# Will this change to a Trainium2 kernel pass its check?

The kernel runs 3 model parts in a row (commandr, nemotron, minicpmd) on the 8 cores of one Trainium2 chip. It is written with Tile and Bass and kept as a source tree under src/, which a build step joins into one file. The check builds it, runs it in the instruction-level simulator with the race detector on, and compares the outputs with a reference. The source before the change passes.

## The change

~~~diff
--- a/src/commandr/layer.py
+++ b/src/commandr/layer.py
@@ -50,15 +50,17 @@
         pass
     buffers.make_out(k, b)
     b.yT = k.arena.get("c.yT", [P, OWN, TOKENS], BF)
-def hand_over(k, b, own, x_next, mean, filler):
-    groups = out.first_half(k, b, (0, 1, 2, 3))
+def hand_over(k, b, own, x_next, norm, filler):
+    groups = out.first_half(k, b, (1, 2, 3))
     filler.add(out.rest(k, b, (4, 5)))
     def finish(j, r):
         ps = handover.fold(k, 6 + j % 2, b.recv[j], [b.xT[:, j, 0:HALF]])
         k.nc.scalar.copy(out=own[:, j, :], in_=ps[:])
+        r.gather(x_next[:, :, j, :], own[:, j, :])
         k.nc.gpsimd.tensor_copy(out=b.yT[:, j, 0:HALF], in_=own[:, j, :])
-        r.gather(x_next[:, :, j, :], own[:, j, :])
-    with Round(k, [t[:] for t in b.recv] + [x_next[:]], 6) as r:
+        norm.add(own[:, j, :])
+    mine, everyone = norm.rows_buffers()
+    with Round(k, [t[:] for t in b.recv] + [x_next[:], everyone], 7) as r:
         for j, jobs in enumerate(groups):
             for _, begin, end in jobs:
                 begin()
@@ -67,11 +69,11 @@
             r.scatter(b.recv[j][:], b.part0[j][:])
             if j == 1:
                 finish(0, r)
-        filler.fill(2)
+        filler.fill(3)
         finish(1, r)
         filler.fill(4)
         finish(2, r)
-        mean.add([x_next[:, c, j, :] for j in range(2) for c in range(8)])
+        norm.rows()
+        r.gather_rows(everyone, mine)
         filler.fill(6)
-        mean.add([x_next[:, c, 2, :] for c in range(8)])
 
--- a/src/common/consts.py
+++ b/src/common/consts.py
@@ -11,6 +11,8 @@
     def more(self):
         self.ones = self.k.arena.get("k.ones", [P, P], BF)
         self.k.nc.gpsimd.memset(self.ones[:], 1.0)
+        self.ones32 = self.k.arena.get("k.ones32", [P, P], F32)
+        self.k.nc.gpsimd.memset(self.ones32[:], 1.0)
         self.mask = self.causal()
     def column(self, value):
         if value not in self.columns:
--- a/src/common/exchange.py
+++ b/src/common/exchange.py
@@ -16,6 +16,8 @@
         return self.cc.wait_inc(sem, inc, acquire=[dst])
     def gather(self, dst, src):
         return self._send(dst, src, repeat="R p f -> S p R f")
+    def gather_rows(self, dst, src):
+        return self._send(dst, src, repeat="R p f -> S (R p) f")
     def scatter(self, dst, src):
         return self._send(dst, src, rearrange="R p S f -> S p R f")
 
--- a/src/common/norms.py
+++ b/src/common/norms.py
@@ -1,4 +1,4 @@
-from src.common.hw import ACT, ALU, BF, F32, P
+from src.common.hw import ACT, ALU, CORES, F32, P
 def row_stats(k, name, parts, eps):
     nc = k.nc
     chunk = nc.vector.BN_STATS_FMAX
@@ -26,39 +26,44 @@
     k.nc.scalar.activation(out=out, in_=total, func=ACT.Ln, scale=1.0 / width, bias=bias)
     k.nc.scalar.activation(out=out, in_=out, func=ACT.Exp, scale=-0.5)
 class ColumnNorm:
-    def __init__(self, k, tiles, n, banks, tmp):
-        self.k, self.tiles, self.n, self.left = k, tiles, n, tiles
-        self.mean_bank, self.var_bank = banks
-        self.mean, self.rstd = tmp
-        self.total = k.arena.bank("mean", [P, n], F32, self.mean_bank)
-    def add(self, parts):
-        for part in parts:
-            first, self.left = self.left == self.tiles, self.left - 1
-            self.k.nc.tensor.matmul(self.total[:], lhsT=self.k.consts.ones[:], rhs=part, start=first, stop=self.left == 0)
-    def center(self, x, squares, out, width, eps, groups):
-        nc, n = self.k.nc, self.n
-        total = self.k.arena.bank("var", [P, n], F32, self.var_bank)
-        nc.vector.tensor_scalar(out=self.mean, in0=self.total[:], scalar1=1.0 / width, scalar2=None, op0=ALU.mult)
-        for i, g in enumerate(groups):
-            wide, sq = [P, g.stop - g.start, n], squares[i % 2]
-            nc.vector.tensor_tensor(out=out[:, g, :], in0=x[:, g, :], in1=self.mean.unsqueeze(1).to_broadcast(wide), op=ALU.subtract)
-            nc.scalar.activation(out=sq[:], in_=out[:, g, :], func=ACT.Square)
-            yield
-            for t in range(wide[1]):
-                tile = g.start + t
-                self.k.nc.tensor.matmul(total[:], lhsT=self.k.consts.ones[:], rhs=sq[:, t, :], start=tile == 0, stop=tile == self.tiles - 1)
-        power(self.k, self.rstd, total[:], width, eps)
-    def scale(self, out, gain, bias, groups):
-        nc, n = self.k.nc, self.n
-        for g in groups:
-            wide = [P, g.stop - g.start, n]
-            nc.vector.tensor_tensor(out=out[:, g, :], in0=out[:, g, :], in1=self.rstd.unsqueeze(1).to_broadcast(wide), op=ALU.mult)
-            for t in range(g.start, g.stop):
-                part, by, plus = out[:, t, :], gain[:, t : t + 1], bias[:, t : t + 1]
-                if t % 2:
-                    nc.scalar.activation(out=part, in_=part, func=ACT.Identity, scale=by, bias=plus)
-                else:
-                    nc.vector.tensor_scalar(out=part, in0=part, scalar1=by, scalar2=plus, op0=ALU.mult, op1=ALU.add)
+    def __init__(self, k, name, tiles, n, bank):
+        self.k, self.name, self.tiles, self.n, self.done = k, name, tiles, n, 0
+        self.sums = k.arena.bank("sums", [P, 2, n], F32, bank)
+    def add(self, part):
+        k, i = self.k, self.done
+        self.done += 1
+        last = self.done == self.tiles
+        sq = k.arena.get(f"{self.name}.sq", [P, self.n], F32, part=i * self.n * 4)
+        k.nc.scalar.activation(out=sq[:], in_=part, func=ACT.Square)
+        k.nc.tensor.matmul(self.sums[:, 0, :], lhsT=k.consts.ones[:], rhs=part, start=i == 0, stop=False, skip_group_check=True)
+        k.nc.tensor.matmul(self.sums[:, 1, :], lhsT=k.consts.ones32[:], rhs=sq[:], start=False, stop=last, skip_group_check=True)
+    def rows_buffers(self):
+        self.mine = self.k.arena.get(f"{self.name}.mine", [1, 2, self.n], F32)
+        self.all = self.k.arena.get(f"{self.name}.all", [CORES, 2 * self.n], F32)
+        return self.mine[:].rearrange("p a n -> p (a n)"), self.all[:]
+    def rows(self):
+        self.k.nc.vector.tensor_copy(out=self.mine[:], in_=self.sums[0:1, :, :])
+    def finish(self, bank, mean, rstd, width, eps):
+        k, nc = self.k, self.k.nc
+        total = k.arena.bank("stats", [P, 2, self.n], F32, bank)
+        nc.tensor.matmul(total[:].rearrange("p a n -> p (a n)"), lhsT=k.consts.ones32[0:CORES, :], rhs=self.all[:], start=True, stop=True)
+        nc.vector.tensor_scalar(out=mean, in0=total[:, 0, :], scalar1=1.0 / width, scalar2=None, op0=ALU.mult)
+        nc.vector.tensor_tensor(out=rstd, in0=mean, in1=mean, op=ALU.mult)
+        nc.vector.scalar_tensor_tensor(out=rstd, in0=total[:, 1, :], scalar=1.0 / width, in1=rstd, op0=ALU.mult, op1=ALU.subtract)
+        power(k, rstd, rstd, 1, eps)
+def column_scale(k, x, out, mean, rstd, gain, bias, groups):
+    nc = k.nc
+    n = x.shape[2]
+    for g in groups:
+        wide = [P, g.stop - g.start, n]
+        nc.vector.tensor_tensor(out=out[:, g, :], in0=x[:, g, :], in1=mean.unsqueeze(1).to_broadcast(wide), op=ALU.subtract)
+        nc.vector.tensor_tensor(out=out[:, g, :], in0=out[:, g, :], in1=rstd.unsqueeze(1).to_broadcast(wide), op=ALU.mult)
+        for t in range(g.start, g.stop):
+            part, by, plus = out[:, t, :], gain[:, t : t + 1], bias[:, t : t + 1]
+            if t % 2:
+                nc.scalar.activation(out=part, in_=part, func=ACT.Identity, scale=by, bias=plus)
+            else:
+                nc.vector.tensor_scalar(out=part, in0=part, scalar1=by, scalar2=plus, op0=ALU.mult, op1=ALU.add)
 def column_rms_norm(k, x, work, out, rstd, gain, width, eps, bank):
     _, tiles, n = x.shape
     k.nc.scalar.activation(out=work, in_=x, func=ACT.Square)
--- a/src/common/plan.py
+++ b/src/common/plan.py
@@ -11,5 +11,6 @@
     [(f"k.{name}", 2 * P, "start", "end") for name in ("ident", "ones", "mask", "crot", "nrot", "mrot")]
     + [("k.columns", 32 * 4, "start", "end")],
 )
+SHARED["k.ones32"] = (int(11.5 * KB), 4 * P, "start", "end")
 SHARED["ring"] = (RING * KB, (TOP - RING) * KB, "start", "end")
 
--- a/src/nemotron/layer.py
+++ b/src/nemotron/layer.py
@@ -5,9 +5,8 @@
 from src.common.hw import ALU, BF, CORES, F32, P
 from src.common.vectors import Vectors
 from src.nemotron import attention, mlp, qkv
-from src.nemotron.plan import GROUP
 from src.nemotron.config import D, EPS, HEADS, KT, LATE, NEXT, OWN, TOKENS, TT, UT
-GROUPS = [slice(i, i + GROUP) for i in range(0, KT, GROUP)]
+GROUPS = [slice(i, i + 3) for i in range(0, KT, 3)]
 def spread(tile):
     return [tile[:, 0:32], tile[:, 32:64]]
 def constants(k):
@@ -18,16 +17,15 @@
 def turn_constants(k, b, bank):
     b.columns = b.vectors.turn(bank)
     b.cos, b.sin = b.angles.turn(bank)
-def column_norm(k, banks):
-    return norms.ColumnNorm(k, KT, TOKENS, banks, [k.arena.get(f"n.{v}", [P, TOKENS], F32)[:] for v in ("mean", "rstd")])
-def normalize(k, b, x, norm, which, fill):
+def column_norm(k, bank):
+    return norms.ColumnNorm(k, "n", OWN, TOKENS, bank)
+def normalize(k, b, x, norm, which, bank, fill):
     b.h = k.arena.get({"a": "n.h", "m": "n.h2"}[which], [P, KT, TOKENS], BF)
-    squares = [k.arena.get(f"n.sq{i}", [P, GROUP, TOKENS], BF) for i in range(2)]
+    mean, rstd = (k.arena.get(f"n.{v}", [P, TOKENS], F32)[:] for v in ("mean", "rstd"))
+    norm.finish(bank, mean, rstd, D, EPS)
+    fill(2)
     view = x[:].rearrange("p r j t -> p (r j) t")
-    for _ in norm.center(view, squares, b.h, D, EPS, GROUPS):
-        fill(1)
-    fill(1)
-    norm.scale(b.h, b.columns[f"g_{which}"], b.columns[f"b_{which}"], GROUPS)
+    norms.column_scale(k, view, b.h, mean, rstd, b.columns[f"g_{which}"], b.columns[f"b_{which}"], GROUPS)
 def attend(k, b, fill):
     get = k.arena.get
     b.qraw = get("n.qraw", [P, HEADS, TOKENS], BF)
@@ -35,6 +33,7 @@
     b.qT = get("n.qT", [P, HEADS, TOKENS], BF)
     b.kT = get("n.kT", [P, TOKENS], BF)
     b.v = get("n.v", [P, TT, P], BF)
+    b.vraw = get("n.vraw", [P, TOKENS], BF)
     b.pA = get("n.pA", [P, HEADS, P], BF)
     b.pB = get("n.pB", [P, HEADS, TOKENS], BF)
     b.pTA = get("n.pTA", [P, HEADS, TOKENS], BF)
@@ -46,9 +45,10 @@
     qkv.project(k, b, (0, 1, 2))
     fill(2)
     qkv.rotate(k, b, (3, 6, 7))
+    qkv.turn_values(k, b, 2)
     fill(2)
     attention.run(k, b, ((0, 2), (6, 7), 0), lambda: fill(4))
-def middle(k, b, mean, fill):
+def middle(k, b, norm, fill):
     get = k.arena.get
     b.part = [get(f"n.part{j}", [P, CORES, TOKENS], BF) for j in range(OWN)]
     recv = [get(f"n.recv{j}", [P, CORES, TOKENS], BF) for j in range(OWN)]
@@ -59,11 +59,13 @@
     def finish(j, r):
         ps = handover.fold(k, 6 + j % 2, recv[j], [b.own0[:, j, :]])
         k.nc.scalar.copy(out=send[:, j, :], in_=ps[:])
+        r.gather(b.x1[:, :, j, :], send[:, j, :])
         k.nc.vector.tensor_copy(out=b.own1[:, j, :], in_=ps[:])
-        r.gather(b.x1[:, :, j, :], send[:, j, :])
-    with Round(k, [t[:] for t in recv] + [b.x1[:]], 6) as r:
+        norm.add(send[:, j, :])
+    mine, everyone = norm.rows_buffers()
+    with Round(k, [t[:] for t in recv] + [b.x1[:], everyone], 7) as r:
         for j in range(OWN):
-            mlp.project(k, b, j, (0, 1, 2, 3), evac)
+            mlp.project(k, b, j, (0, 1, 3), evac)
             r.scatter(recv[j][:], b.part[j][:])
         fill(2)
         finish(0, r)
@@ -71,11 +73,9 @@
         finish(1, r)
         fill(2)
         finish(2, r)
-        mean.add([b.x1[:, c, 0, :] for c in range(8)])
-        fill(2)
-        mean.add([b.x1[:, c, 1, :] for c in range(8)])
-        fill(4)
-        mean.add([b.x1[:, c, 2, :] for c in range(8)])
+        norm.rows()
+        r.gather_rows(everyone, mine)
+        fill(5)
 def feed(k, b, between):
     get = k.arena.get
     b.hid = get("n.hid", [P, UT, TOKENS], BF)
--- a/src/nemotron/plan.py
+++ b/src/nemotron/plan.py
@@ -4,7 +4,6 @@
 ROWS = OWN * TOKENS
 WIDE = KT * TOKENS * 2
 PART = CORES * TOKENS * 2
-GROUP = 6
 BUFFERS = {
     **pack(CONST + 6.5, [("n.columns", 4 * KT * 4, "start", "end"), ("n.cos", TOKENS * 2, "start", "end"), ("n.sin", TOKENS * 2, "start", "end")]),
     **pack(
@@ -28,13 +27,21 @@
             ("n.pB", HEADS * TOKENS * 2, "n.norm1", "n.attn"),
             ("n.pTA", HEADS * TOKENS * 2, "n.norm1", "n.attn"),
             ("n.pTB", HEADS * 64 * 2, "n.norm1", "n.attn"),
+            ("n.vraw", TOKENS * 2, "n.norm1", "n.attn"),
             ("n.soft", 64, "n.norm1", "n.attn"),
             ("n.rtmp", 2 * TOKENS * 4, "n.norm1", "n.attn"),
         ],
     ),
     **pack(LOW + 9, [(f"n.part{j}", PART, "n.proj", "n.proj") for j in range(OWN)]),
     **pack(LOW + 18.75, [("n.mixT", HEADS * TOKENS * 2, "n.norm1", "n.proj")]),
-    **pack(LOW + 20, [(f"n.sq{i}", GROUP * TOKENS * 2, "c.hand", "n.norm2") for i in range(2)]),
+    **pack(
+        LOW + 20,
+        [
+            ("n.sq", OWN * TOKENS * 4, "c.hand", "n.norm2"),
+            ("n.mine", 2 * TOKENS * 4, "c.hand", "n.norm2"),
+            ("n.all", 2 * TOKENS * 4, "c.hand", "n.norm2"),
+        ],
+    ),
     **pack(LOW + 27, [("n.x0", WIDE, "c.out0", "n.norm1")]),
     **pack(LOW + 27, [("n.x1", WIDE, "n.qkv", "n.norm2")]),
     **pack(
@@ -60,6 +67,6 @@
     ),
     **pack(LOW + 18.5, [("n.partB", KT * LATE * 2, "n.up", "n.sum")]),
     **pack(LOW + 53.25, [("n.recvB", KT * LATE * 2, "n.sum", "n.sum")]),
-    **pack(LOW + 39, [(f"n.all{t}", CORES * OWN * P * 2, "n.write", "n.write") for t in range(TT)]),
+    **pack(LOW + 39, [(f"n.out{t}", CORES * OWN * P * 2, "n.write", "n.write") for t in range(TT)]),
 }
 
--- a/src/nemotron/qkv.py
+++ b/src/nemotron/qkv.py
@@ -1,5 +1,5 @@
 from src.common import rope
-from src.common.hw import F32, P
+from src.common.hw import BF, F32, P
 from src.nemotron.config import HEADS, KT, TOKENS, TT
 HALF = KT // 2
 def weight(k, part, kt, cols):
@@ -8,28 +8,26 @@
     nc = k.nc
     low = k.arena.bank("nq", [P, 2, TOKENS], F32, banks[0])
     high = k.arena.bank("nqk", [P, 2, TOKENS], F32, banks[1])
-    val = k.arena.bank("nv", [P, TT, P], F32, banks[2])
-    jobs = [(low, 0, "q", 0), (low, 1, "q", 1), (high, 0, "q", 2), (high, 1, "k", 0)]
+    val = k.arena.bank("nv", [P, TOKENS], F32, banks[2])
+    jobs = [(low[:, 0, :], "q", 0), (low[:, 1, :], "q", 1), (high[:, 0, :], "k", 0), (high[:, 1, :], "q", 2), (val[:], "v", 0)]
     for kt in range(KT):
-        begin, end = kt == 0, kt == KT - 1
-        for ps, i, part, g in jobs:
+        for i, (ps, part, g) in enumerate(jobs):
             nc.tensor.matmul(
-                ps[:, i, :], lhsT=weight(k, part, kt, slice(g * P, (g + 1) * P)), rhs=b.h[:, kt, :],
-                start=begin and i == 0, stop=end and i == 1, skip_group_check=True,
-            )
-        for t in range(TT):
-            rows = min(P, TOKENS - t * P)
-            nc.tensor.matmul(
-                val[0:rows, t, :], lhsT=b.h[:, kt, t * P : t * P + rows], rhs=weight(k, "v", kt, slice(0, P)),
-                start=begin and t == 0, stop=end and t == TT - 1, skip_group_check=True,
+                ps, lhsT=weight(k, part, kt, slice(g * P, (g + 1) * P)), rhs=b.h[:, kt, :],
+                start=kt == 0 and i % 2 == 0, stop=kt == KT - 1 and i != 0 and i != 2, skip_group_check=True,
             )
     k.stream.free(*(f"n.{part}.{i}" for part in "qkv" for i in (0, HALF)))
+    nc.vector.tensor_copy(out=b.kraw[:], in_=high[:, 0, :])
+    nc.scalar.copy(out=b.vraw[:], in_=val[:])
+    nc.vector.tensor_copy(out=b.qraw[:, 2, :], in_=high[:, 1, :])
     nc.scalar.copy(out=b.qraw[:, 0:2, :], in_=low[:])
-    nc.vector.tensor_copy(out=b.kraw[:], in_=high[:, 1, :])
-    nc.vector.tensor_copy(out=b.qraw[:, 2, :], in_=high[:, 0, :])
+def turn_values(k, b, bank):
+    ps = k.arena.bank("nvflip", [P, TT, P], BF, bank)
     for t in range(TT):
         rows = min(P, TOKENS - t * P)
-        nc.scalar.copy(out=b.v[0:rows, t, :], in_=val[0:rows, t, :])
+        k.nc.tensor.transpose(out=ps[0:rows, t, :], in_=b.vraw[:, t * P : t * P + rows], identity=k.consts.ident[:])
+    k.nc.scalar.copy(out=b.v[:, 0, :], in_=ps[:, 0, :])
+    k.nc.scalar.copy(out=b.v[0 : TOKENS - P, 1, :], in_=ps[0 : TOKENS - P, 1, :])
 def rotate(k, b, banks):
     turn = k.consts.nrot
     rope.rotate(k, b.kT[:].unsqueeze(1), b.kraw[:].unsqueeze(1), turn, b.cos[:], b.sin[:], banks[0], b.rtmp[:, 0:1, :])
--- a/src/nemotron/write.py
+++ b/src/nemotron/write.py
@@ -19,7 +19,7 @@
         ps = transpose.blocks(k, "nflip", bank, [b.yT[:, j, t * P : t * P + rows] for j in range(OWN)], rows)
         k.nc.scalar.copy(out=b.ynat[0:rows, t, :, :], in_=ps[:])
 def send(k, b):
-    b.full = [k.arena.get(f"n.all{t}", [P, CORES, OWN * P], BF) for t in range(TT)]
+    b.full = [k.arena.get(f"n.out{t}", [P, CORES, OWN * P], BF) for t in range(TT)]
     root.send(k, [(b.full[t][:], b.ynat[:, t, :, :].rearrange("p j d -> p (j d)")) for t in range(TT)])
 def save(k, b, out, t):
     rows = min(P, TOKENS - t * P)
--- a/src/schedule.py
+++ b/src/schedule.py
@@ -65,15 +65,15 @@
         norms.tables(k)
         n.own0 = k.arena.get("n.own0", [P, OWN, TOKENS], BF)
         n.x0 = k.arena.get("n.x0", [P, CORES, OWN, TOKENS], BF)
-        mean = nemotron.column_norm(k, (0, 1))
-        commandr.hand_over(k, c, n.own0, n.x0, mean, filler)
-        nemotron.normalize(k, n, n.x0, mean, "a", fill)
+        norm = nemotron.column_norm(k, 0)
+        commandr.hand_over(k, c, n.own0, n.x0, norm, filler)
+        nemotron.normalize(k, n, n.x0, norm, "a", 1, fill)
         nemotron.attend(k, n, fill)
-        mean = nemotron.column_norm(k, (2, 3))
-        nemotron.middle(k, n, mean, fill)
+        norm = nemotron.column_norm(k, 2)
+        nemotron.middle(k, n, norm, fill)
         filler.drain()
         c_write.scatter(k, c)
-        nemotron.normalize(k, n, n.x1, mean, "m", fill)
+        nemotron.normalize(k, n, n.x1, norm, "m", 3, fill)
         filler.add(c_write.sums(k, c, (6, 7)) + c_write.flips(k, c, (4, 5)))
         def send():
             filler.drain()
~~~

## Review

The change moves the column norm to per-core row sums gathered across cores. It adds a seventh transfer, a gather_rows call, to the Round in hand_over and to the one in the Nemotron middle. How does Round in src/common/exchange.py use its count argument, and what does it wait on?

~~~text
$ cat -n src/common/exchange.py | sed -n '1,80p'
1	from src.common.hw import GROUP
2	class Round:
3	    def __init__(self, k, outs, sends):
4	        self.k, self.used = k, 0
5	        self.guard = k.tc.collective(replica_groups=GROUP, shared_outs=list(outs), sems=sends)
6	    def __enter__(self):
7	        self.cc = self.guard.__enter__()
8	        return self
9	    def __exit__(self, *error):
10	        assert error[0] or self.used == len(self.cc.sems)
11	        return self.guard.__exit__(*error)
12	    def _send(self, dst, src, **form):
13	        sem = self.cc.sems[self.used]
14	        self.used += 1
15	        inc = self.cc.remote_dma_broadcast_einops(dst, src, remote_sem=sem, **form)
16	        return self.cc.wait_inc(sem, inc, acquire=[dst])
17	    def gather(self, dst, src):
18	        return self._send(dst, src, repeat="R p f -> S p R f")
19	    def scatter(self, dst, src):
20	        return self._send(dst, src, rearrange="R p S f -> S p R f")
~~~

The change adds k.ones32 at 11.5 KB to the shared plan. Which shared buffers lie around that address in src/common/plan.py?

~~~text
$ cat -n src/common/plan.py | sed -n '1,60p'
1	from src.common.hw import KB, P
2	CONST, LOW, RING, TOP = 0, 12, 87, 207
3	def pack(base, rows):
4	    out, at = {}, int(base * KB)
5	    for name, size, first, last in rows:
6	        out[name] = (at, size, first, last)
7	        at += -(-size // 32) * 32
8	    return out
9	SHARED = pack(
10	    CONST,
11	    [(f"k.{name}", 2 * P, "start", "end") for name in ("ident", "ones", "mask", "crot", "nrot", "mrot")]
12	    + [("k.columns", 32 * 4, "start", "end")],
13	)
14	SHARED["ring"] = (RING * KB, (TOP - RING) * KB, "start", "end")
~~~

The change places n.sq, n.mine, n.all and n.vraw in the Nemotron plan. Where do the neighbouring buffers lie and over which phases do they live?

~~~text
$ cat -n src/nemotron/plan.py | sed -n '1,70p'
1	from src.common.hw import CORES, P
2	from src.common.plan import CONST, LOW, pack
3	from src.nemotron.config import HEADS, KT, LATE, NEXT, OWN, TOKENS, TT, UT
4	ROWS = OWN * TOKENS
5	WIDE = KT * TOKENS * 2
6	PART = CORES * TOKENS * 2
7	GROUP = 6
8	BUFFERS = {
9	    **pack(CONST + 6.5, [("n.columns", 4 * KT * 4, "start", "end"), ("n.cos", TOKENS * 2, "start", "end"), ("n.sin", TOKENS * 2, "start", "end")]),
10	    **pack(
11	        LOW + 65,
12	        [("n.rows", P * 2, "start", "c.ffn")]
13	        + [(f"n.{part}.table", TT * 32 * 2, "start", "c.ffn") for part in ("cos", "sin")]
14	        + [(f"n.{part}.wide", TT * P * 2, "start", "c.ffn") for part in ("cos", "sin")],
15	    ),
16	    **pack(LOW, [("n.h", WIDE, "c.out1", "n.qkv")]),
17	    **pack(LOW, [(f"n.recv{j}", PART, "n.attn", "n.proj") for j in range(OWN)]),
18	    **pack(LOW, [("n.h2", WIDE, "n.norm2", "n.up")]),
19	    **pack(
20	        LOW + 9,
21	        [
22	            ("n.qraw", HEADS * TOKENS * 2, "n.norm1", "n.attn"),
23	            ("n.kraw", TOKENS * 2, "n.norm1", "n.attn"),
24	            ("n.qT", HEADS * TOKENS * 2, "n.norm1", "n.attn"),
25	            ("n.kT", TOKENS * 2, "n.norm1", "n.attn"),
26	            ("n.v", TT * P * 2, "n.norm1", "n.attn"),
27	            ("n.pA", HEADS * P * 2, "n.norm1", "n.attn"),
28	            ("n.pB", HEADS * TOKENS * 2, "n.norm1", "n.attn"),
29	            ("n.pTA", HEADS * TOKENS * 2, "n.norm1", "n.attn"),
30	            ("n.pTB", HEADS * 64 * 2, "n.norm1", "n.attn"),
31	            ("n.soft", 64, "n.norm1", "n.attn"),
32	            ("n.rtmp", 2 * TOKENS * 4, "n.norm1", "n.attn"),
33	        ],
34	    ),
35	    **pack(LOW + 9, [(f"n.part{j}", PART, "n.proj", "n.proj") for j in range(OWN)]),
36	    **pack(LOW + 18.75, [("n.mixT", HEADS * TOKENS * 2, "n.norm1", "n.proj")]),
37	    **pack(LOW + 20, [(f"n.sq{i}", GROUP * TOKENS * 2, "c.hand", "n.norm2") for i in range(2)]),
38	    **pack(LOW + 27, [("n.x0", WIDE, "c.out0", "n.norm1")]),
39	    **pack(LOW + 27, [("n.x1", WIDE, "n.qkv", "n.norm2")]),
40	    **pack(
41	        LOW + 68.5,
42	        [
43	            ("n.own0", ROWS * 2, "c.out0", "n.proj"),
44	            ("n.mean", TOKENS * 4, "c.out0", "n.norm2"),
45	            ("n.rstd", TOKENS * 4, "c.out0", "n.norm2"),
46	            ("n.send", ROWS * 2, "c.out0", "n.norm2"),
47	            ("n.own1", ROWS * 4, "c.out0", "n.sum"),
48	        ],
49	    ),
50	    **pack(
51	        LOW + 9,
52	        [
53	            ("n.hid", UT * TOKENS * 2, "n.up", "n.down"),
54	            ("n.partA", KT * NEXT * 2, "n.up", "n.hand"),
55	            ("n.recvA", KT * NEXT * 2, "n.up", "n.hand"),
56	            ("n.yT", ROWS * 2, "n.up", "n.write"),
57	            ("n.next", OWN * NEXT * 2, "n.up", "n.hand"),
58	            ("n.ynat", TT * OWN * P * 2, "n.sum", "n.write"),
59	        ],
60	    ),
61	    **pack(LOW + 18.5, [("n.partB", KT * LATE * 2, "n.up", "n.sum")]),
62	    **pack(LOW + 53.25, [("n.recvB", KT * LATE * 2, "n.sum", "n.sum")]),
63	    **pack(LOW + 39, [(f"n.all{t}", CORES * OWN * P * 2, "n.write", "n.write") for t in range(TT)]),
64	}
~~~

The change puts n.sq, n.mine and n.all in src/nemotron/plan.py from LOW plus 20 KB over phases c.hand to n.norm2. How does src/common/arena.py turn offset, part and bank into tiles, and does it check lifetimes or overlaps?

~~~text
$ cat -n src/common/arena.py | sed -n '1,42p'
1	from src.common.hw import BANK, KB, width
2	from src.common.stages import INDEX
3	SBUF_BYTES = 207 * KB
4	BANKS = 8
5	def check(plan):
6	    rows = sorted(plan.items(), key=lambda row: row[1][0])
7	    for i, (name, (at, size, first, last)) in enumerate(rows):
8	        assert at % 32 == 0 and 0 <= at and at + size <= SBUF_BYTES, (name, at, size)
9	        assert INDEX[first] <= INDEX[last], name
10	        for other, (at2, _, first2, last2) in rows[i + 1 :]:
11	            if at2 >= at + size:
12	                break
13	            apart = INDEX[last] < INDEX[first2] or INDEX[last2] < INDEX[first]
14	            assert apart, f"{name} and {other} share bytes while both live"
15	class Arena:
16	    def __init__(self, tc, stack, plan):
17	        check(plan)
18	        self.plan = plan
19	        self.taken = set()
20	        self.sbuf = stack.enter_context(tc.sbuf_pool(name="arena", bufs=1))
21	        self.psum = stack.enter_context(tc.psum_pool(name="banks", bufs=1))
22	        self.count = 0
23	    def unique(self, name):
24	        self.count += 1
25	        return f"{name.replace('.', '_')}_{self.count}"
26	    def get(self, name, shape, dtype, part=0):
27	        at, size, _, _ = self.plan[name]
28	        need = width(dtype)
29	        for n in shape[1:]:
30	            need *= n
31	        assert part + need <= size, (name, shape, part + need, size)
32	        return self.at(name, shape, dtype, at + part)
33	    def at(self, name, shape, dtype, offset):
34	        label = self.unique(name)
35	        return self.sbuf.tile(list(shape), dtype, name=label, tag=label, offset=offset)
36	    def bank(self, name, shape, dtype, bank):
37	        need = width(dtype)
38	        for n in shape[1:]:
39	            need *= n
40	        assert bank * BANK + need <= BANKS * BANK, (name, bank, need)
41	        label = self.unique(name)
42	        return self.psum.tile(list(shape), dtype, name=label, tag=label, offset=bank * BANK)
~~~

src/common/plan.py placed constants from zero and LOW at 12 KB. Who lies at 11.5 KB in the Command R plan, and who shares LOW plus 20 to LOW plus 27 KB in the phases from c.hand on?

~~~text
$ cat -n src/commandr/plan.py | sed -n '1,57p'
1	from src.commandr.config import FT, HALF, HEADS, KT, OWN, TOKENS, TT
2	from src.common.hw import CORES, P
3	from src.common.plan import CONST, LOW, pack
4	PART = CORES * HALF * 2
5	BUFFERS = {
6	    **pack(
7	        CONST + 2,
8	        [
9	            ("c.columns", KT * 4, "start", "end"),
10	            ("c.cos", TOKENS * 2, "start", "end"),
11	            ("c.sin", TOKENS * 2, "start", "end"),
12	            ("c.stats", 1024, "start", "c.qkv"),
13	        ],
14	    ),
15	    **pack(LOW, [("c.hT", KT * TOKENS * 2, "start", "c.ffn")]),
16	    **pack(LOW, [(f"c.part0{j}", PART, "c.out0", "c.hand") for j in range(3)] + [(f"c.recv0{j}", PART, "c.out0", "c.hand") for j in range(3)]),
17	    **pack(
18	        LOW + 24,
19	        [
20	            ("c.qraw", HEADS * TOKENS * 2, "start", "c.attn"),
21	            ("c.kraw", TOKENS * 2, "start", "c.attn"),
22	            ("c.qT", HEADS * TOKENS * 2, "start", "c.attn"),
23	            ("c.kT", TOKENS * 2, "start", "c.attn"),
24	            ("c.v", TT * P * 2, "start", "c.attn"),
25	            ("c.p0", TOKENS * 2, "start", "c.attn"),
26	            ("c.p1", TOKENS * 2, "start", "c.attn"),
27	            ("c.pT0", TT * TOKENS * 2, "start", "c.attn"),
28	            ("c.pT1", TT * TOKENS * 2, "start", "c.attn"),
29	            ("c.soft", 96, "start", "c.attn"),
30	            ("c.rtmp", HEADS * P * 4, "start", "c.attn"),
31	            ("c.ktmp", P * 4, "start", "c.attn"),
32	            ("c.gate0", TOKENS * 4, "start", "c.ffn"),
33	            ("c.gate1", TOKENS * 4, "start", "c.ffn"),
34	        ],
35	    ),
36	    **pack(LOW + 36, [("c.part1", 3 * PART, "c.out0", "c.sum")]),
37	    **pack(
38	        LOW + 45,
39	        [
40	            ("c.mixT", HEADS * TOKENS * 2, "start", "c.out1"),
41	            ("c.hidT", FT * TOKENS * 2, "start", "c.out1"),
42	            ("c.xcol", TT * OWN * P * 2, "start", "c.ffn"),
43	            ("c.xT", OWN * TOKENS * 2, "start", "c.sum"),
44	        ],
45	    ),
46	    **pack(LOW + 59.25, [("c.yT", OWN * TOKENS * 2, "c.out0", "c.write"), ("c.part3", CORES * TOKENS * 2, "c.out0", "c.sum")]),
47	    **pack(
48	        LOW + 59.25,
49	        [("c.rows", P * 2, "start", "c.qkv")]
50	        + [(f"c.{part}.table", TT * 64 * 2, "start", "c.qkv") for part in ("cos", "sin")]
51	        + [(f"c.{part}.wide", TT * P * 2, "start", "c.qkv") for part in ("cos", "sin")],
52	    ),
53	    **pack(LOW + 9, [("c.recv1", 3 * PART, "n.norm2", "c.sum")]),
54	    **pack(LOW + 45, [("c.recv3", CORES * TOKENS * 2, "n.norm2", "c.sum")]),
55	    **pack(LOW + 53.25, [("c.ynat", TT * OWN * P * 2, "c.sum", "c.write")]),
56	    **pack(LOW + 27, [(f"c.all{t}", CORES * OWN * P * 2, "c.write", "c.write") for t in range(TT)]),
57	}
~~~

The plans use names such as TOKENS, OWN, KT and HEADS without values. Which values does src/nemotron/config.py give them?

~~~text
$ grep -rnE '^(from|import|[A-Z_0-9, ]+ = )' src/nemotron/config.py
1:from types import SimpleNamespace
2:from src.common.hw import CORES, P
3:TOKENS = 192
4:TT = 2
5:D = 3072
6:KT = D // P
7:OWN = KT // CORES
8:HEADS = 3
9:UP = 9216 // CORES
10:UT = UP // P
11:EPS = 1e-5
12:NEXT = 32
13:LATE = TOKENS - NEXT
14:ATTENTION = SimpleNamespace(HEADS=HEADS, TOKENS=TOKENS, SCALE=0.088388348)
~~~

The change shortens the bank group (0, 1, 2, 3) of hand_over to (1, 2, 3). How do the jobs of src/commandr/out.py take their banks from the tuple, now of length three?

~~~text
$ cat -n src/commandr/out.py | sed -n '1,46p'
1	from src.commandr.config import BLOCKS, FT, HALF, HEADS, TOKENS
2	from src.common import gemm
3	from src.common.evac import Evacuator
4	from src.common.hw import CORES, F32, P
5	TILE_US = 1.1
6	def operands(k, b, tile, tokens):
7	    c, o = next((c, tile * P - c) for c, cols in BLOCKS if c <= tile * P < c + cols)
8	    w_o, w_down = k.stream[f"c.o.{c}"], k.stream[f"c.down.{c}"]
9	    pairs = [(w_o[:, g, o : o + P], b.mixT[:, g, tokens]) for g in range(HEADS)]
10	    return pairs + [(w_down[:, f, o : o + P], b.hidT[:, f, tokens]) for f in range(FT)]
11	def pair(k, b, parts, out, bank, evac, after=None):
12	    box = []
13	    def job(i):
14	        def start():
15	            if not i:
16	                box.append(k.arena.bank("out", [P, len(parts), HALF], F32, bank))
17	            gemm.accumulate(k, box[0][:, i, :], operands(k, b, *parts[i]))
18	            if i and after:
19	                after()
20	        return TILE_US, start, (lambda: evac.copy(out, box[0][:])) if i else None
21	    return [job(i) for i in range(2)]
22	def first_half(k, b, banks):
23	    evac = Evacuator(k)
24	    tokens = slice(0, HALF)
25	    res = []
26	    for j in range(3):
27	        jobs = []
28	        for i, core in enumerate(range(0, CORES, 2)):
29	            parts = [(core * 3 + j, tokens), ((core + 1) * 3 + j, tokens)]
30	            jobs += pair(k, b, parts, b.part0[j][:, core : core + 2, :], banks[i % len(banks)], evac)
31	        res.append(jobs)
32	    return res
33	def rest(k, b, banks):
34	    evac = Evacuator(k)
35	    free = lambda c: lambda: k.stream.free(f"c.o.{c}", f"c.down.{c}")
36	    jobs = []
37	    halves = [slice(0, HALF), slice(HALF, TOKENS)]
38	    part1 = b.part1[:].rearrange("p s j t -> p (s j) t")
39	    for t in range(0, 24, 2):
40	        after = free((t + 1) // 3 * 384 if t % 6 == 4 else t // 3 * 384) if t % 6 else None
41	        jobs += pair(k, b, [(t, halves[1]), (t + 1, halves[1])], part1[:, t : t + 2, :], banks[t // 2 % 2], evac, after)
42	    for core in range(CORES):
43	        after = free(3072 + core // 4 * 512) if core % 4 == 3 else None
44	        out = b.part3[:, core, :].rearrange("p (a t) -> p a t", a=2)
45	        jobs += pair(k, b, [(24 + core, half) for half in halves], out, banks[core % 2], evac, after)
46	    return jobs
~~~

The kraw copy now reads the half of bank nqk that is finished before the other half. Which docs pages speak of PSUM zeroing, accumulation groups and bank sharing?

~~~text
$ grep -rnE 'skip_group_check|zero region|pending|same bank|accumulation group|has_written|bank.*(collision|conflict|overlap)' docs
(library or docs, not printed)
~~~

By the Tile page (02-tile.md line 303), Tile serializes a matmul and another engine's access to one bank of one tensor, so the kraw copy waits for both halves. Open hazards: remote-write ordering of n.all and x1, one-row broadcast limits, semaphore reuse. src/common/exchange.py showed that each send is followed by a wait_inc that names its destination in acquire. Which Python file in lib/concourse defines the collective, with its shared_outs and wait_inc?

~~~text
$ grep -rnE 'def (collective|wait_inc)\b|shared_outs:' lib/concourse
(library or docs, not printed)
~~~

The grep named lib/concourse/tile.py line 2266 for the collective. How does it take semaphores, and when may peers write the shared outputs?

~~~text
$ cat -n lib/concourse/tile.py | sed -n '2266,2345p'
(library or docs, not printed)
~~~

The first lines of _collective_alloc name a ring of slots, so 7 instead of 6 shifts later users. What orders a slot taken by two collectives?

~~~text
$ cat -n lib/concourse/tile.py | sed -n '2345,2424p'
(library or docs, not printed)
~~~

By the comment on lines 2422 to 2424, the ready signal is held back until the announced arrivals have come on its own slots and on those of the collective before it with the same key, save the ones which that collective settled; the ring size stays unread. The overlap of stages c.hand, n.norm1, n.attn, n.proj and n.norm2 rests on their order. Which order does src/common/stages.py give, and does n.all meet another buffer in it?

~~~text
$ cat -n src/common/stages.py | sed -n '1,29p'
1	ORDER = (
2	    "start",
3	    "c.qkv",
4	    "c.attn",
5	    "c.ffn",
6	    "c.out0",
7	    "c.hand",
8	    "c.out1",
9	    "n.norm1",
10	    "n.qkv",
11	    "n.attn",
12	    "n.proj",
13	    "n.norm2",
14	    "c.sum",
15	    "c.write",
16	    "n.up",
17	    "n.down",
18	    "n.hand",
19	    "m.cache",
20	    "m.q",
21	    "n.sum",
22	    "m.attn",
23	    "m.mix",
24	    "n.write",
25	    "m.ffn",
26	    "m.final",
27	    "end",
28	)
29	INDEX = {name: i for i, name in enumerate(ORDER)}
~~~

Lines 7 to 13 show the order of the stages from c.hand to n.norm2. The encoding of the merged "(R p)" pattern stays open, as does the slot ring size. What does the check return?

## Verdict

1. The change replaces the sums over gathered x0 and x1 by sums over each core's own tiles, sent as one row per core into n.all.
2. Memory: k.ones32 fills 11776 to 12288, which is LOW. n.sq 2304, n.mine 1536 and n.all 1536 bytes end at LOW+25.25 KB, below n.x0 at LOW+27. c.hT ends at LOW+24 KB and, like c.qraw, is gone before c.hand. With n.vraw the attention pack is 9024 bytes from LOW+9, ending below n.mixT at LOW+18.75. Closed.
3. Banks: sums holds bank 0 while first_half uses 1, 2, 3, rest 4, 5 and fold 6, 7; later bank 2 beside 0, 1, 3. Closed.
4. PSUM groups: in sums, nq, nqk and nv, one matmul sets start, the first one issued into the tile. The kraw copy is ordered after both halves of nqk because Tile serializes a matmul and another engine's access to one bank of one tensor (02-tile.md line 303).
5. Remote writes: n.all is in shared_outs, and wait_inc acquires it before the matmul in finish. Seven sends match seven slots. A ready signal is held back until the announced arrivals have come on its own slots and on those of the collective before it with that key, save the ones which that collective settled (tile.py lines 2422 to 2424); ring size unread, so partly open.
6. Values: the variance is a difference of FP32 sums; precision is likely enough, though open.
7. The heaviest risk, the one-row "(R p)" broadcast, stays open; it likely encodes.

Forecast: passes.

## The check

~~~text
tile_stack_commandr_nemotron_minicpmd.py: 51 modules, 1969 lines
Relative error of output 0 in the simulator: 4.578e-03
Relative error of output 1 in the simulator: 8.330e-03
Relative error of output 2 in the simulator: 8.889e-03
1 passed
~~~

## What the pass rests on

The check returned a pass, with relative errors of 4.578e-03, 8.330e-03 and 8.889e-03, so the merged broadcast encodes. Which failure follows if the wait for the row transfer acquires the sender's row, n.mine, in place of the gathered n.all?

The matmul in ColumnNorm.finish reads n.all, which the eight cores write row by row. The wait_inc in _send names that destination in acquire, so the matmul waits for the arrivals of all rows. The patch keeps the send, its slot and its count, but names the source n.mine in acquire. No acquire then names n.all, which the local matmul reads, so the matmul should run before or beside them: an unordered access that the race detector should report, or a read of unwritten bytes.

~~~diff
--- a/src/common/exchange.py
+++ b/src/common/exchange.py
@@ -17,7 +17,10 @@
     def gather(self, dst, src):
         return self._send(dst, src, repeat="R p f -> S p R f")
     def gather_rows(self, dst, src):
-        return self._send(dst, src, repeat="R p f -> S (R p) f")
+        sem = self.cc.sems[self.used]
+        self.used += 1
+        inc = self.cc.remote_dma_broadcast_einops(dst, src, remote_sem=sem, repeat="R p f -> S (R p) f")
+        return self.cc.wait_inc(sem, inc, acquire=[src])
     def scatter(self, dst, src):
         return self._send(dst, src, rearrange="R p S f -> S p R f")
 
~~~

The build should accept the kernel. The run should fail on n.all, read by the first statistics matmul: likely the uninitialized or conflicting read message, otherwise a RaceCondition between a remote write and the TensorE read.

~~~text
tile_stack_commandr_nemotron_minicpmd.py: 51 modules, 1972 lines
E   concourse.bass_interp.WorkerRaceCondition: Worker process crashed during simulation: 1 (exit code 1), 2 (exit code 1), 3 (exit code 1), 4 (exit code 1), 5 (exit code 1), 6 (exit code 1), 7 (exit code 1), 8 (exit code 1)
E   Worker 1 raised bass_rust.RaceCondition: Multi-core race on n_all_204_2143: prior op issued by core 0, current op issued by core 0 (detected on core 0)
E   READ(n_all_204_2143) without proper synchronization with prior op WRITE(n_all_204_2143) that updates collective_6_88 to 2, but this READ only waited on collective_6_88 >= 0.
E   Prior Instruction I-2615 :  PL RemoteDMABroadcastHostgenTriggerAnt wait:S[DVE_88]>=158 out=[dt.float32@n_all_204_2143_set:[[384, 8], [1, 384]]] in=[dt.float32@n_mine_203_2142_set:[[384, 1], [1, 384]]] contiguous_bytes=1536 remote_sem=131 remote_sem_name=collective_6_88 local_sem_update=SyncUpdate(sync_type='semaphore', id=148, ant_name='DMAHOSTGEN3_88', update_mode='sem-add-imm', update_value=16, update_reg=None) src_stride_d=0 src_stride_i=0 src_stride_j=0 dst_stride_s=262144 dst_stride_i=0 dst_stride_j=0 dim_i=1 dim_j=1 dst_shared=False cce=0 cce_dtype=0 replica_group_size=8 port_peer_only=False  layer=timed_kernel
E   Current Instruction I-2708 :  PE Matmult wait:S[DMAHOSTGEN3_88]>=32 out=[dt.float32@stats_243_2707_set:[[384, 128], [1, 384]]] in=[dt.float32@n_all_204_2143_set:[[384, 8], [1, 384]], dt.float32@k_ones32_52_311_set:[[128, 8], [1, 128]]] start_tensor_calc=True stop_tensor_calc=True tile_size=(32, 128) tile_position=(0, 0)  update:S[PE_88]++1 layer=timed_kernel
E   Prior WRITE AP: PhysicalAccessPattern(ap=[[384, 1], [1, 384]], offset=0, dtype=dt.float32, dynamic_ap_info=None, memref='n_all_204_2143', memsetref='n_all_204_2143_set', shape_register=None, bass_ap=None)
E   Current READ AP: PhysicalAccessPattern(ap=[[384, 8], [1, 384]], offset=0, dtype=dt.float32, dynamic_ap_info=None, memref='n_all_204_2143', memsetref='n_all_204_2143_set', shape_register=None, bass_ap=None)
E   Shadow view of prior WRITE:1138
E   Shadow view of current READ:1144
E   Prior Instruction Traceback:
E     File "test_sim_stack_commandr_nemotron_minicpmd.py", line 1161, in test_tile_stack_commandr_nemotron_minicpmd
E       _rtest()
E     File "test_sim_stack_commandr_nemotron_minicpmd.py", line 867, in test_tile_stack_commandr_nemotron_minicpmd
E       _ret = tile_stack_commandr_nemotron_minicpmd_kernel(tc, ins, outs)
E     File "src/main.py:5, in tile_stack_commandr_nemotron_minicpmd_kernel
E       schedule__run(tc, ins, outs)
E     File "src/schedule.py:69, in schedule__run
E       commandr_layer__hand_over(k, c, n.own0, n.x0, norm, filler)
E     File "src/commandr/layer.py:77, in commandr_layer__hand_over
E       r.gather_rows(everyone, mine)
E     File "src/common/exchange.py:22, in gather_rows
E       inc = self.cc.remote_dma_broadcast_einops(dst, src, remote_sem=sem, repeat="R p f -> S (R p) f")
E     File "concourse/tile.py", line 989, in remote_dma_broadcast_einops
E     File "concourse/bass.py", line 830, in remote_dma_broadcast_einops
E   Current Instruction Traceback:
E     File "test_sim_stack_commandr_nemotron_minicpmd.py", line 1161, in test_tile_stack_commandr_nemotron_minicpmd
E       _rtest()
E     File "test_sim_stack_commandr_nemotron_minicpmd.py", line 867, in test_tile_stack_commandr_nemotron_minicpmd
E       _ret = tile_stack_commandr_nemotron_minicpmd_kernel(tc, ins, outs)
E     File "src/main.py:5, in tile_stack_commandr_nemotron_minicpmd_kernel
E       schedule__run(tc, ins, outs)
E     File "src/schedule.py:70, in schedule__run
E       nemotron_layer__normalize(k, n, n.x0, norm, "a", 1, fill)
E     File "src/nemotron/layer.py:25, in nemotron_layer__normalize
E       norm.finish(bank, mean, rstd, nemotron_config__D, nemotron_config__EPS)
E     File "src/common/norms.py:49, in finish
E       nc.tensor.matmul(total[:].rearrange("p a n -> p (a n)"), lhsT=k.consts.ones32[0:common_hw__CORES, :], rhs=self.all[:], start=True, stop=True)
E   caused by RuntimeError: in instruction I-2708: OpDebugInfo(OpDebugInfoData { op_name: None, tensorizer_id: None, filename: Some("tile_stack_commandr_nemotron_minicpmd.py"), lineno: Some(749), bass_funcname: Some("common_norms__ColumnNorm.finish"), kernel_name: Some("test_tile_stack_commandr_nemotron_minicpmd:timed_kernel"), 
E   (The other workers' errors are in this exception's `raised`, and on stderr.)
1 failed
~~~

## Why

In src/common/exchange.py, the gather_rows that passed goes through _send, whose wait_inc names the destination, n.all, in acquire. The statistics matmul in ColumnNorm.finish reads n.all. With n.mine named there instead and the send unchanged, worker 1 raised a RaceCondition on n_all: the prior write updates collective_6_88 to 2, but of that semaphore the matmul had waited only for >= 0. The wait it carries, DMAHOSTGEN3_88 >= 32, did not order the two. So the pass rests in part on this acquire; the runs do not isolate the memory placement, the banks or the entry of n.all in shared_outs.

In these runs, the check passed where the wait of each gather acquired its destination, and n.all raced where the wait of its transfer acquired the source.

Read before the verdict: src/common/exchange.py:1-80, src/common/plan.py:1-60, src/nemotron/plan.py:1-70, src/common/arena.py:1-42, src/commandr/plan.py:1-57, src/commandr/out.py:1-46, lib/concourse/tile.py:2266-2345, lib/concourse/tile.py:2345-2424, src/common/stages.py:1-29.
